# Will this change to a Trainium2 kernel pass its check?

The kernel runs 3 model parts in a row (glmedge, zamba, falcon3) on the 8 cores of one Trainium2 chip. It is written with Tile and Bass and kept as a source tree under src/, which a build step joins into one file. The check builds it, runs it in the instruction-level simulator with the race detector on, and compares the outputs with a reference. The source before the change passes.

## The change

~~~diff
--- a/src/common/pipeline.py
+++ b/src/common/pipeline.py
@@ -2,12 +2,12 @@
     def __init__(self, k):
         self.k, self.nc, self.turn = k, k.nc, 0
         self.filled, self.by_act, self.by_dve = (k.tc.alloc_semaphore(f"pipe_{name}") for name in ("filled", "by_act", "by_dve"))
-    def piece(self, products, used, evacuate=None):
+    def piece(self, products, used, evacuate=None, shared=False):
         self.turn += 1
         done = {}
         with self.k.tc.tile_critical(name=f"pipe_{self.turn}", done=done) as section:
             for bank, stationary, moving, first, last in products:
-                matmul = self.nc.tensor.matmul(bank, stationary, moving, start=first, stop=last)
+                matmul = self.nc.tensor.matmul(bank, stationary, moving, start=first, stop=last, skip_group_check=shared)
             matmul.then_inc(self.filled, 1)
             done[self.filled, 1] = used
             if evacuate:
--- a/src/glmedge/qkv.py
+++ b/src/glmedge/qkv.py
@@ -1,16 +1,22 @@
 from src.common.types import ACT, BF16, F32, KT, P
 from src.glmedge.plan import QK, V
+EACH = 4
 def project(k, g, i):
-    nc = k.nc
+    nc, pipe, factor = k.nc, k.pipe, g.factor[i]
     bank, _ = k.arena.pair("qkv")
-    for n in range(KT):
-        x = k.exchange.operand(i, n)
-        for at, w in ((slice(0, 256), g.wq), (slice(256, 384), g.wk), (slice(384, 512), g.wv)):
-            first, last = n == 0 and at.start == 0, n == KT - 1 and at.stop == 512
-            k.stream.mark = nc.tensor.matmul(bank[:, at], x, w[n], start=first, stop=last, skip_group_check=True).ins.name
-        yield 512
-    g.qk[i] = k.arena.tile(QK, [P, 384], F32, "qk", i)
-    nc.scalar.activation(g.qk[i][:], bank[:, :384], ACT.Copy, scale=g.factor[i][:])
-    g.v[i] = k.arena.tile(V, [P, P], BF16, "v", i)
-    nc.vector.tensor_scalar_mul(g.v[i][:], bank[:, 384:512], g.factor[i][:])
+    qk, v = g.qk[i], g.v[i] = k.arena.tile(QK, [P, 384], F32, "qk", i), k.arena.tile(V, [P, P], BF16, "v", i)
+    parts = ((slice(0, 256), g.wq), (slice(256, 384), g.wk), (slice(384, 512), g.wv))
+    def evacuate():
+        pipe.act(lambda: nc.scalar.activation(qk[:], bank[:, :384], ACT.Copy, scale=factor[:]))
+        pipe.dve(lambda: nc.vector.tensor_scalar_mul(v[:], bank[:, 384:512], factor[:]))
+        return {(pipe.by_act, 1): [qk], (pipe.by_dve, 1): [v, bank, factor]}
+    for first in range(0, KT, EACH):
+        products = [
+            (bank[:, at], k.exchange.operand(i, n), w[n], n == 0 and at.start == 0, n == KT - 1 and at.stop == 512)
+            for n in range(first, first + EACH) for at, w in parts
+        ]
+        used = [k.exchange.b[i], *(t for _, w in parts for t in w.tiles_of(first, first + EACH))]
+        last = first + EACH == KT
+        pipe.piece(products, used if last else [*used, bank], evacuate if last else None, shared=True)
+        yield 512 * EACH
 
--- a/src/glmedge/wo.py
+++ b/src/glmedge/wo.py
@@ -1,18 +1,22 @@
 from src.common.residual import ROUNDED, X1, send_turned
 from src.common.types import ALU, BF16, F32, KT, OWN, P
+EACH = 8
 def attention_out(k, g, i, side=False):
-    nc = k.nc
+    nc, pipe = k.nc, k.pipe
     bank = k.arena.wide("wo") if side else k.arena.pair("wo")[0]
-    for n in range(KT):
-        mixed = k.exchange.a[i][:, n // 2, n % 2 * P : n % 2 * P + P]
-        k.stream.mark = nc.tensor.matmul(bank[:, :OWN], mixed, g.wo[n], start=n == 0, stop=n == KT - 1).ins.name
+    rounded = g.rounded[i] = k.arena.tile(ROUNDED, [P, OWN], BF16, "x1_bf16", i)
+    x1 = g.x1[i] = k.arena.tile(X1, [P, OWN], F32, "x1", i)
+    def evacuate():
+        for out in (rounded, x1):
+            pipe.dve(lambda: nc.vector.tensor_tensor(out[:], bank[:, :OWN], g.x_own[:, i, :], ALU.add))
+        return {(pipe.by_dve, 1): [rounded], (pipe.by_dve, 2): [x1, bank, g.x_own]}
+    for first in range(0, KT, EACH):
+        mixed = lambda n: k.exchange.a[i][:, n // 2, n % 2 * P : n % 2 * P + P]
+        products = [(bank[:, :OWN], mixed(n), g.wo[n], n == 0, n == KT - 1) for n in range(first, first + EACH)]
+        used, last = [k.exchange.a[i], *g.wo.tiles_of(first, first + EACH)], first + EACH == KT
+        pipe.piece(products, used if last else [*used, bank], evacuate if last else None)
         if not side:
-            yield OWN
-    rounded = k.arena.tile(ROUNDED, [P, OWN], BF16, "x1_bf16", i)
-    nc.vector.tensor_tensor(rounded[:], bank[:, :OWN], g.x_own[:, i, :], ALU.add)
-    g.rounded[i] = rounded
-    g.x1[i] = k.arena.tile(X1, [P, OWN], F32, "x1", i)
-    nc.vector.tensor_tensor(g.x1[i][:], bank[:, :OWN], g.x_own[:, i, :], ALU.add)
+            yield OWN * EACH
 def second_norm(k, g, i):
     yield 900
     send_turned(k, i, g.rounded[i], k.vectors.own("g_m"))
--- a/src/zamba/inproj.py
+++ b/src/zamba/inproj.py
@@ -1,8 +1,10 @@
 from src.common.exchange import sums
 from src.common.norms import rstd_of_parts
-from src.common.types import ALU, BF16, F32, KT, P, WIDTH
+from src.common.tables import SILU
+from src.common.types import ACT, ALU, BF16, F32, KT, P, WIDTH
 from src.zamba.config import CHANNELS, EPS, HEADS, TAPS
 from src.zamba.plan import DIAGONAL, FACTOR_ROW, SILU_Z, TILES_U
+EACH = 4
 def factors(k, z, i):
     nc = k.nc
     factor = z.factor[i] = z.stat(i)
@@ -17,39 +19,42 @@
         nc.tensor.matmul(bank[:, :P], k.consts.ones[:], diagonal[:, part, :], start=part == 0, stop=part == 1)
     z.row[i] = k.arena.tile(FACTOR_ROW, [P, P], F32, "factor_row", i)
     nc.scalar.copy(z.row[i][:], bank[:, :P])
-def to_tokens(k, z, i, row, tiles):
-    count = tiles.stop - tiles.start
-    raw = z.u_bank[i][tiles.start // (TILES_U - 1)][:, : count * P].rearrange("p (m f) -> p m f", m=count)
+def to_tokens(k, z, i, bank, tiles):
+    count, pipe = tiles.stop - tiles.start, k.pipe
+    raw = bank[:, : count * P].rearrange("p (m f) -> p m f", m=count)
     out = z.u[:, tiles, TAPS - 1 + i * P : TAPS - 1 + i * P + P]
-    k.nc.vector.tensor_tensor(out, raw, row[:].unsqueeze(1).to_broadcast([P, count, P]), ALU.mult)
+    row = z.row[i][:].unsqueeze(1).to_broadcast([P, count, P])
+    pipe.dve(lambda: k.nc.vector.tensor_tensor(out, raw, row, ALU.mult))
+    return {(pipe.by_dve, 1): [z.u, bank, z.row[i]]}
 def project_steps_and_states(k, z, i):
-    nc = k.nc
     z.u_bank[i] = [k.arena.main(n, f"u{n}") for n in range(2)]
-    bank = z.u_bank[i][1]
+    bank, x = z.u_bank[i][1], lambda n: k.exchange.operand(i, n)
     z.steps[i] = bank[:, P : P + HEADS]
-    for n in range(KT):
-        k.stream.mark = nc.tensor.matmul(z.steps[i], k.exchange.operand(i, n), z.wdt[:, n, :], start=n == 0, stop=n == KT - 1).ins.name
-        yield 50
-    for n in range(KT):
-        k.stream.mark = nc.tensor.matmul(bank[:, :P], z.wbc[:, n, :], k.exchange.operand(i, n), start=n == 0, stop=n == KT - 1).ins.name
-        yield P
-    to_tokens(k, z, i, z.row[i], slice(TILES_U - 1, TILES_U))
+    k.pipe.piece([(z.steps[i], x(n), z.wdt[:, n, :], n == 0, n == KT - 1) for n in range(KT)], [k.exchange.b[i], z.wdt, bank])
+    yield 50 * KT
+    states = [(bank[:, :P], z.wbc[:, n, :], x(n), n == 0, n == KT - 1) for n in range(KT)]
+    k.pipe.piece(states, [k.exchange.b[i], z.wbc], lambda: to_tokens(k, z, i, bank, slice(TILES_U - 1, TILES_U)))
+    yield P * KT
 def project_values(k, z, i, tiles):
     bank = z.u_bank[i][0]
     for m in tiles:
-        for n in range(KT):
-            w = z.wval[n, m * P : m * P + P]
-            to = bank[:, m * P : m * P + P]
-            k.stream.mark = k.nc.tensor.matmul(to, w, k.exchange.operand(i, n), start=n == 0, stop=n == KT - 1).ins.name
-            yield P
-    if m == TILES_U - 2:
-        to_tokens(k, z, i, z.row[i], slice(0, TILES_U - 1))
+        w = lambda n: z.wval[n, m * P : m * P + P]
+        products = [(bank[:, m * P : m * P + P], w(n), k.exchange.operand(i, n), n == 0, n == KT - 1) for n in range(KT)]
+        used, last = [k.exchange.b[i], *z.wval.tiles], m == TILES_U - 2
+        k.pipe.piece(products, used if last else [*used, bank], (lambda: to_tokens(k, z, i, bank, slice(0, TILES_U - 1))) if last else None)
+        yield P * KT
 def project_gate(k, z, i):
-    bank = k.arena.main(2, "z")
-    for n in range(KT):
-        to = bank[:, :CHANNELS]
-        k.stream.mark = k.nc.tensor.matmul(to, k.exchange.operand(i, n), z.wz[n], start=n == 0, stop=n == KT - 1).ins.name
-        yield CHANNELS
-    z.silu_z[i] = k.arena.tile(SILU_Z, [P, CHANNELS], BF16, "silu_z", i)
-    k.tables.silu(z.silu_z[i][:], bank[:, :CHANNELS], scale=z.factor[i][:])
+    bank, factor, pipe = k.arena.main(2, "z"), z.factor[i], k.pipe
+    silu_z = k.arena.tile(SILU_Z, [P, CHANNELS], BF16, "silu_z", i)
+    def evacuate():
+        pipe.act(lambda: k.nc.scalar.activation(silu_z[:], bank[:, :CHANNELS], ACT.Silu, scale=factor[:]))
+        return {(pipe.by_act, 1): [silu_z, bank, factor]}
+    for first in range(0, KT, EACH):
+        products = [(bank[:, :CHANNELS], k.exchange.operand(i, n), z.wz[n], n == 0, n == KT - 1) for n in range(first, first + EACH)]
+        used, last = [k.exchange.b[i], *z.wz.tiles_of(first, first + EACH)], first + EACH == KT
+        if last:
+            k.tables.use(SILU)
+        pipe.piece(products, used if last else [*used, bank], evacuate if last else None)
+        yield CHANNELS * EACH
+    z.silu_z[i] = silu_z
 
--- a/src/zamba/out.py
+++ b/src/zamba/out.py
@@ -15,13 +15,12 @@
     sum_squares(nc, square[:], gated[:].rearrange("p (s c) -> p s c", s=2), partial[:, :2, :OWN])
     nc.vector.tensor_copy(sums(partial[:]), square[:].unsqueeze(1).to_broadcast([P, CORES, 1]))
 def project_out(k, z, i):
-    nc, partial, mix_t = k.nc, z.partial, z.mix_t[i]
+    pipe, partial, mix_t = k.pipe, z.partial, z.mix_t[i]
     for c in range(4):
-        bank, copy = k.arena.main(2 + c % 2, "zout"), (nc.vector.tensor_copy if c % 2 else nc.scalar.copy)
-        for m in range(4):
-            w = z.wo[m, slice(512 * c, 512 * c + 512)]
-            k.stream.mark = nc.tensor.matmul(bank[:], mix_t[:, m, :], w, start=m == 0, stop=m == 3).ins.name
-            yield 512
-        copy(partial[:, 2 * c : 2 * c + 2, :OWN], bank[:].rearrange("p (s c) -> p s c", s=2))
+        bank, out = k.arena.main(2 + c % 2, "zout"), partial[:, 2 * c : 2 * c + 2, :OWN]
+        products = [(bank[:], mix_t[:, m, :], z.wo[m, slice(512 * c, 512 * c + 512)], m == 0, m == 3) for m in range(4)]
+        evacuate = lambda: pipe.copy_out(c % 2, out, bank[:].rearrange("p (s c) -> p s c", s=2), [bank, partial])
+        pipe.piece(products, [mix_t, *z.wo.tiles], evacuate)
+        yield 512 * 4
     k.exchange.scatter(("a", i), k.exchange.a[i][:], partial[:])
 
~~~

## Review

The diff moves the projection matmuls of qkv.py, wo.py, inproj.py and out.py into the piece method of src/common/pipeline.py and adds a shared flag there. How does piece order its matmuls, evacuations and semaphores, and what do act, dve and copy_out do with their counts?

~~~text
$ cat -n src/common/pipeline.py | sed -n '1,60p'
1	class Pipeline:
2	    def __init__(self, k):
3	        self.k, self.nc, self.turn = k, k.nc, 0
4	        self.filled, self.by_act, self.by_dve = (k.tc.alloc_semaphore(f"pipe_{name}") for name in ("filled", "by_act", "by_dve"))
5	    def piece(self, products, used, evacuate=None):
6	        self.turn += 1
7	        done = {}
8	        with self.k.tc.tile_critical(name=f"pipe_{self.turn}", done=done) as section:
9	            for bank, stationary, moving, first, last in products:
10	                matmul = self.nc.tensor.matmul(bank, stationary, moving, start=first, stop=last)
11	            matmul.then_inc(self.filled, 1)
12	            done[self.filled, 1] = used
13	            if evacuate:
14	                done |= evacuate()
15	        self.k.stream.mark = section.name
16	    def act(self, emit):
17	        self.nc.scalar.wait_ge(self.filled, 1)
18	        emit().then_inc(self.by_act, 1)
19	    def dve(self, emit, after_act=0):
20	        self.nc.vector.wait_ge(self.filled, 1)
21	        if after_act:
22	            self.nc.vector.wait_ge(self.by_act, after_act)
23	        emit().then_inc(self.by_dve, 1)
24	    def copy_out(self, on_dve, out, bank, finished):
25	        (self.dve if on_dve else self.act)(lambda: (self.nc.vector.tensor_copy if on_dve else self.nc.scalar.copy)(out, bank))
26	        return {(self.by_dve if on_dve else self.by_act, 1): finished}
~~~

Piece increments filled once after its last matmul, and act and dve wait for filled at 1, with done mapping counts to tiles; no clear is visible there. The diff allocates qk, v, rounded, x1 and silu_z through k.arena before the matmuls and moves bank use into sections. How does src/common/arena.py place tiles and banks and end their lives?

~~~text
$ cat -n src/common/arena.py | sed -n '1,75p'
1	from typing import NamedTuple
2	from concourse.bass import MemoryType
3	from src.common.types import BF16, F32, P
4	REGIONS = {
5	    "gate_up": 49152,
6	    "down": 24576,
7	    "qkv": 16384,
8	    "wo": 8192,
9	    "zin": 37120,
10	    "ring_a": 3 * 4128,
11	    "ring_b": 3 * 4128,
12	    "small_x": 1024,
13	    "const": 4288,
14	    "resid": 6784,
15	    "partial": 2 * 4128,
16	    "temp_a": 9216,
17	    "temp_b": 23072,
18	}
19	BANK = 2048
20	class Place(NamedTuple):
21	    region: str
22	    offset: int
23	    size: int = 0
24	    copies: int = 1
25	    def at(self, i):
26	        return START[self.region] + self.offset + (i % self.copies) * self.size
27	def starts():
28	    at, out = 0, {}
29	    for name, size in REGIONS.items():
30	        assert size % 32 == 0, name
31	        out[name] = at
32	        at += size
33	    return out
34	START = starts()
35	class Arena:
36	    MAIN, SIDE, SINGLE = (0, 2), (4,), (6, 7)
37	    def __init__(self, tc, stack):
38	        self.sbuf = stack.enter_context(tc.sbuf_pool(name="arena", bufs=1))
39	        self.psum = stack.enter_context(tc.psum_pool(name="banks", bufs=1))
40	        self.turn = {self.MAIN: 0, self.SIDE: 0, self.SINGLE: 0}
41	    def tile(self, place, shape, dtype, name, i=0):
42	        width = 4 if dtype == F32 else 2
43	        for n in shape[1:]:
44	            width *= n
45	        end = place.offset + (place.size * place.copies if place.size else width)
46	        assert end <= REGIONS[place.region] and (not place.size or width <= place.size), (name, end, width)
47	        return self.sbuf.tile(list(shape), dtype, name=f"{name}_{i}", offset=place.at(i))
48	    def _banks(self, name, slots, size, dtype):
49	        self.turn[slots] += 1
50	        at = slots[(self.turn[slots] - 1) % len(slots)] * BANK
51	        return self.psum.tile([P, size // (4 if dtype == F32 else 2)], dtype, name=name, offset=at)
52	    def pair(self, name):
53	        self.turn[self.MAIN] += 1
54	        at = self.MAIN[(self.turn[self.MAIN] - 1) % len(self.MAIN)]
55	        return [self.psum.tile([P, 512], F32, name=f"{name}_{n}", offset=(at + n) * BANK) for n in range(2)]
56	    def main(self, n, name):
57	        return self.psum.tile([P, 512], F32, name=name, offset=n * BANK)
58	    def wide(self, name):
59	        return self._banks(name, self.SIDE, 2 * BANK, F32)
60	    def single(self, name, dtype=F32):
61	        return self._banks(name, self.SINGLE, BANK, dtype)
~~~

Piece passes its done dictionary to tile_critical, yet nothing printed shows how that section starts, clears its semaphores or handles tiles missing from done. Where in lib/concourse are tile_critical and its done argument defined?

~~~text
$ grep -rnE 'tile_critical|\bdone\b' lib/concourse
(library or docs, not printed)
~~~

arena.py lines 19 to 57 put tiles at fixed offsets, and the first bank of a pair alternates between 0 and 2. The grep in lib/concourse pointed to tile_rust.pyi line 849 for tile_critical with done. The new qkv.py lists bank and factor under by_dve 1 although act also reads both: what does the section promise for a tile listed at one count?

~~~text
$ cat -n lib/concourse/tile_rust.pyi | sed -n '845,924p'
(library or docs, not printed)
~~~

Those stub lines gave the signature of tile_critical and no promise for done. The new qkv.py reads bank by act and dve but lists bank and factor at by_dve 1 alone. Where does docs describe the done argument, its counts, and the tiles that two engines use?

~~~text
$ grep -rnE 'tile_critical|done=' docs
(library or docs, not printed)
~~~

The grep pointed to docs/trainium-docs/programming-models/02-tile.md lines 118 to 160; by line 147, a tile listed under more than one key counts as done once each of those values has been reached, and the values are counted from where the section begins. How does the page treat a tile listed at one count while another engine still uses it, and two writes of one engine inside a section?

~~~text
$ cat -n docs/trainium-docs/programming-models/02-tile.md | sed -n '116,176p'
(library or docs, not printed)
~~~

The page showed that a listed tile counts as finished for Tile once its listed values are reached, and that the kernel has to list true ones. Hazards: bank and factor in qkv.py listed at by_dve 1 while act reads them; early tiles over live bytes; the Silu table between use and activation; tiles_of lists. Who else takes these banks, places and methods?

~~~text
$ grep -rnE 'arena\.(pair|main)\(|pipe\.|after_act|def tiles_of|tables\.use|Place\(|attention_out|qkv\.project|project\(|g\.qk\[|factor\[i\] =' src
src/schedule.py:21:        loom.weave(qkv.project(k, g, i), norm, *attend)
src/schedule.py:31:    loom.weave(wo.attention_out(k, g, 0))
src/schedule.py:36:    loom.weave(wo.attention_out(k, g, 1), attend[2])
src/schedule.py:41:        yield from wo.attention_out(k, g, 2, side=True)
src/common/arena.py:20:class Place(NamedTuple):
src/common/stream.py:42:            at = Place(place.region, place.offset + first * columns * 2)
src/common/stream.py:57:    def tiles_of(self, first, last):
src/common/consts.py:4:AT = {name: Place("const", 256 * i) for i, name in enumerate(("ident", "upto", "after", "ones", "hide"))}
src/common/consts.py:5:EPSILONS = Place("const", 256 * len(AT))
src/common/vectors.py:4:RAW, TURNED, ROW, SPREAD = Place("const", 1344), Place("const", 1600), Place("const", 1728), Place("const", 2304)
src/common/vectors.py:5:PAIRS_RAW, PAIRS = Place("const", 4160), Place("const", 4192)
src/common/exchange.py:4:RING_A, RING_B = Place("ring_a", 0, 4128, 3), Place("ring_b", 0, 4128, 3)
src/common/exchange.py:5:SMALL = Place("small_x", 0)
src/common/pipeline.py:19:    def dve(self, emit, after_act=0):
src/common/pipeline.py:21:        if after_act:
src/common/pipeline.py:22:            self.nc.vector.wait_ge(self.by_act, after_act)
src/common/residual.py:6:X1, ROUNDED, X2, X3 = Place("resid", 0, 1024, TILES), Place("resid", 3072, 512, TILES), Place("resid", 3072), Place("resid", 0)
src/common/residual.py:7:SENT, JUNK = Place("resid", 4608, 544, TILES), Place("resid", 6240)
src/common/residual.py:8:PARTIAL, TOTAL = Place("partial", 0, 4128, 2), Place("temp_a", 8192)
src/zamba/inproj.py:8:    factor = z.factor[i] = z.stat(i)
src/zamba/inproj.py:27:    z.u_bank[i] = [k.arena.main(n, f"u{n}") for n in range(2)]
src/zamba/inproj.py:48:    bank = k.arena.main(2, "z")
src/zamba/plan.py:6:WZ, WVAL, WBC, WDT, WO = Place("zin", 0), Place("zin", 16384), Place("zin", 32768), Place("zin", 36864), Place("qkv", 0)
src/zamba/plan.py:7:SKIP, FACTORS = Place("const", 3936), Place("const", 4064, 32, TILES)
src/zamba/plan.py:8:U, INTER, TAPS_D, SKIP_D = (Place("temp_b", at) for at in (0, 3872, 14592, 19712))
src/zamba/plan.py:9:VAL_T, GATED = Place("temp_b", 4896), Place("temp_b", 4896)
src/zamba/plan.py:10:PUT, GET = Place("temp_b", 5920, 256, TILES), Place("temp_b", 6688)
src/zamba/plan.py:11:VAL_DT, MIX_T, DECAYED = Place("temp_b", 6944), Place("temp_b", 6944), Place("temp_b", 7968, 1024, 2)
src/zamba/plan.py:12:STEPS, FADE, CROSS = Place("temp_b", 10016), Place("temp_b", 10016), Place("temp_b", 12064)
src/zamba/plan.py:13:FACTOR_ROW, DIAGONAL, DECAYS = Place("temp_b", 12832, 512, 2), Place("temp_b", 13856), Place("temp_b", 14368)
src/zamba/plan.py:14:SILU_Z, SMALL, STATS = Place("temp_b", 20736, 1024, 2), Place("temp_b", 22784, 32, 5), Place("temp_b", 14464, 32, 4)
src/zamba/out.py:20:        bank, copy = k.arena.main(2 + c % 2, "zout"), (nc.vector.tensor_copy if c % 2 else nc.scalar.copy)
src/glmedge/prologue.py:26:    total = g.factor[i] = g.stat(i)
src/glmedge/mlp.py:17:    banks = {half: [k.arena.main(2 * half + n, "gate_up") for n in range(2)] for half in halves}
src/glmedge/mlp.py:24:            pipe.act(lambda: nc.scalar.activation(silu[half][:], gate[:, :HALF], ACT.Silu, scale=factor[:]))
src/glmedge/mlp.py:26:            pipe.dve(lambda: nc.vector.scalar_tensor_tensor(out, up[:, :HALF], factor[:], silu[half][:], ALU.mult, ALU.mult), after_act=count)
src/glmedge/mlp.py:28:        return {(pipe.by_act, len(halves)): [], (pipe.by_dve, len(halves)): finished}
src/glmedge/mlp.py:36:            pipe.piece(products, used + [bank for half in halves for bank in banks[half]])
src/glmedge/mlp.py:38:            k.tables.use(SILU_SET)
src/glmedge/mlp.py:39:            pipe.piece(products, used, evacuate)
(71 lines in all)
~~~

The grep showed qkv.project and attention_out called in src/schedule.py from line 21, and mlp.py line 26 is a dve use with after_act, which the new qkv.py omits. Bank order and early allocation depend on what is traced between. In which order does src/schedule.py interleave projections, attention and attention_out, and which user of the pair comes next?

~~~text
$ cat -n src/schedule.py | sed -n '1,80p'
1	from concourse import mybir
2	from src.common.weave import Side, drain
3	from src.falcon3 import chain as falcon3_chain, keys, rope as falcon3_rope
4	from src.falcon3.plan import Falcon3
5	from src.glmedge import attention, finish as glmedge_finish, mlp, prologue, qkv, wo
6	from src.glmedge.plan import Glmedge
7	from src.zamba import chain, finish as zamba_finish, inproj, out
8	from src.zamba.plan import Zamba
9	ENGINES = {getattr(mybir.EngineType, name) for name in ("PE", "Activation", "DVE", "Pool", "SP")}
10	def loads(k, g, z, f):
11	    g.load_first()
12	    g.load_rest()
13	    for layer in (g, z, f):
14	        layer.load_vectors()
15	def attention_part(k, g):
16	    loom, due = k.loom, k.exchange.due
17	    loom.weave(prologue.first_norm(k, g, 0))
18	    attend = []
19	    for i in range(3):
20	        norm = Side(prologue.first_norm(k, g, i + 1) if i < 2 else iter(()))
21	        loom.weave(qkv.project(k, g, i), norm, *attend)
22	        drain(norm)
23	        if i == 0:
24	            g.load_own()
25	            k.vectors.load()
26	        attend.append(Side(attention.attend(k, g, i)))
27	    loom.until(lambda: attend[1].done, *attend[:2])
28	    loom.reach(due["a", 0])
29	    k.vectors.turn()
30	    k.stream.release(4)
31	    loom.weave(wo.attention_out(k, g, 0))
32	    norm = Side(wo.second_norm(k, g, 0))
33	    loom.until(lambda: norm.done, norm, attend[2])
34	    k.stream.release(4)
35	    loom.reach(due["a", 1], attend[2])
36	    loom.weave(wo.attention_out(k, g, 1), attend[2])
37	    norm = Side(wo.second_norm(k, g, 1))
38	    loom.until(lambda: norm.done and attend[2].done, norm, attend[2])
39	    def last_tile():
40	        yield k.exchange.left(("a", 2)) + 5000
41	        yield from wo.attention_out(k, g, 2, side=True)
42	        yield from wo.second_norm(k, g, 2)
43	    return Side(last_tile())
44	def mlp_part(k, g, z, f, last):
45	    loom = k.loom
46	    first, second = Side(mlp.factor(k, g, 0)), Side(mlp.factor(k, g, 1))
47	    loom.until(lambda: first.done, first, last)
48	    k.stream.need("gate and up")
49	    loom.stream.wait = 0
50	    loom.weave(mlp.gate_up(k, g, 0, (0, 1)), second, last)
51	    k.read_rank()
52	    z.load_weights()
53	    loom.until(lambda: last.done and second.done, second, last)
54	    z.make_constants()
55	    f.make_constants()
56	    sides, keys_0 = [], Side(keys.turn_keys(k, f, 0), 8000)
57	    for i in range(3):
58	        turned = Side(mlp.turn_hidden(k, g, i), 3000)
59	        if i < 2:
60	            loom.until(lambda: i + 1 in g.factor_m, *sides)
61	            loom.weave(mlp.gate_up(k, g, i + 1, (0,)), turned, keys_0, *sides)
62	        else:
63	            drain(keys_0)
64	            z.start()
65	            loom.until(lambda: 0 in z.row, *sides)
66	            k.stream.need("values")
67	            loom.weave(inproj.project_steps_and_states(k, z, 0), turned, *sides)
68	            loom.weave(inproj.project_values(k, z, 0, (0, 1)), turned, *sides)
69	        loom.until(lambda: turned.done, turned, *sides)
70	        k.stream.need("down")
71	        k.stream.rate = 190.0
72	        loom.weave(mlp.down(k, g, i), *sides)
73	        sides.append(Side(finished(k, g, z, i)))
74	        if i == 0:
75	            factor = Side(mlp.factor(k, g, 2))
76	            sides.append(factor)
77	        if i < 2:
78	            loom.weave(mlp.gate_up(k, g, i + 1, (1,)), keys_0, *sides)
79	    return sides
80	def finished(k, g, z, i):
~~~

Not yet shown: the users of the pair banks beyond the lines printed, since the last list stopped short. The new qkv.py takes arena.pair and allocates qk and v early. Which lines of src/glmedge take a bank from pair, wide or single, use g.qk, g.v or g.factor, or place tiles in QK and V?

~~~text
$ grep -rnE 'arena\.|g\.(qk|v|factor)\[|Place\(' src/glmedge
src/glmedge/prologue.py:12:        bank = k.arena.single("x_t", BF16)[:].rearrange("p (n f) -> p n f", n=8)
src/glmedge/prologue.py:26:    total = g.factor[i] = g.stat(i)
src/glmedge/prologue.py:27:    junk = k.arena.tile(PARTIAL, [P, WIDTH], BF16, "squares", i)
src/glmedge/mlp.py:17:    banks = {half: [k.arena.main(2 * half + n, "gate_up") for n in range(2)] for half in halves}
src/glmedge/mlp.py:18:    silu = {half: k.arena.tile(SILU, [P, HALF], BF16, "silu", half) for half in halves}
src/glmedge/mlp.py:20:        g.hid[i, half] = k.arena.tile(HID, [P, HALF], BF16, "hid", 2 * i + half)
src/glmedge/mlp.py:42:    g.hid_t[i] = k.arena.tile(HID_T, [P, BLOCKS, P], BF16, "hid_t", i)
src/glmedge/mlp.py:44:        bank = k.arena.single("hid_t", BF16)[:].rearrange("p (n f) -> p n f", n=8)
src/glmedge/mlp.py:51:    partial = k.arena.tile(PARTIAL, [P, CORES, OWN + 2], BF16, "partial", i)
src/glmedge/mlp.py:53:        bank = k.arena.main(2 + c % 2 if c < 2 or i == TILES - 1 else c % 2, "down")
src/glmedge/rope.py:7:    heads = g.qk[i][:].rearrange("p (h e) -> p h e", h=3)
src/glmedge/rope.py:8:    out = k.arena.tile(TURNED_QK, [P, 384], BF16, "qk_turned", i)
src/glmedge/rope.py:15:        t = k.arena.tile(place, [P, 3, 32, 2], F32, name, i)
src/glmedge/rope.py:24:    bank = k.arena.single("qk_t", BF16)[:].rearrange("p (n f) -> p n f", n=8)
src/glmedge/rope.py:26:    q_t = k.arena.tile(Q_T, [P, 2, P], BF16, "q_t", i)
src/glmedge/plan.py:6:WQ, WK, WV = Place("qkv", 0), Place("qkv", 8192), Place("qkv", 12288)
src/glmedge/plan.py:7:WO, GATE, UP, DOWN = Place("wo", 0), Place("gate_up", 0), Place("gate_up", 24576), Place("down", 0)
src/glmedge/plan.py:8:X, X_OWN = Place("down", 0, 4096, TILES), Place("zin", 32768)
src/glmedge/plan.py:9:COS, SIN, GAIN, GAIN_RAW = (Place("const", at) for at in (3456, 3648, 3840, 3904))
src/glmedge/plan.py:10:STATS, FACTORS = Place("temp_b", 14080, 32, 16), Place("const", 4064, 32, TILES)
src/glmedge/plan.py:11:QK, TURNED_QK, BY_COS, BY_SIN = (Place("temp_b", at) for at in (0, 1536, 2304, 3072))
src/glmedge/plan.py:12:V, K_T, Q_T = Place("temp_b", 3840, 256, TILES), Place("temp_b", 4608), Place("temp_b", 5376, 512, 2)
src/glmedge/plan.py:13:PROBS, PROBS_T, MIXED = Place("temp_b", 6400, 1536, 2), Place("temp_b", 9472, 1536, 2), Place("temp_b", 12544, 512, TILES)
src/glmedge/plan.py:14:SILU, HID, HID_T = Place("temp_a", 0, 768, 2), Place("temp_a", 1536, 768, 4), Place("temp_a", 4608, 1536, 2)
src/glmedge/plan.py:19:        tile = k.arena.tile
src/glmedge/plan.py:31:        return self.k.arena.tile(place, [P, width], F32, "stat", n)
src/glmedge/plan.py:36:        raw = k.arena.tile(GAIN_RAW, [P, KT], BF16, "gain_raw")
src/glmedge/plan.py:37:        self.gain = k.arena.tile(GAIN, [P, KT], F32, "gain")
src/glmedge/finish.py:8:        g.all_x2 = k.arena.tile(X2, [P, TILES, OWN], BF16, "x2")
src/glmedge/attention.py:10:    scores = k.arena.wide("scores")[:].rearrange("p (h s) -> p h s", h=HEADS)
src/glmedge/attention.py:14:    probs = k.arena.tile(PROBS, [P, HEADS, 384], BF16, "probs", i)
src/glmedge/attention.py:25:    bank = k.arena.single("probs_t", BF16)[:].rearrange("p (n f) -> p n f", n=8)
src/glmedge/attention.py:27:    probs_t = k.arena.tile(PROBS_T, [P, 6, P], BF16, "probs_t", i)
src/glmedge/attention.py:30:    mix = k.arena.single("mix")
src/glmedge/attention.py:33:        nc.tensor.matmul(mix[:, : 2 * P], g.v[s][:], both, start=s == 0, stop=s == i)
src/glmedge/attention.py:34:    mixed = k.arena.tile(MIXED, [P, 2 * P], BF16, "mixed", i)
src/glmedge/wo.py:5:    bank = k.arena.wide("wo") if side else k.arena.pair("wo")[0]
src/glmedge/wo.py:11:    rounded = k.arena.tile(ROUNDED, [P, OWN], BF16, "x1_bf16", i)
src/glmedge/wo.py:14:    g.x1[i] = k.arena.tile(X1, [P, OWN], F32, "x1", i)
src/glmedge/qkv.py:5:    bank, _ = k.arena.pair("qkv")
(44 lines in all)
~~~

The schedule puts attend 0 beside project 1 from line 21, and plan.py line 11 gives QK one place at temp_b offset 0 without copies, so new qk_1 shares the bytes of qk_0 and is allocated before the matmuls. What does the Tile page say of a tile allocated at an offset over a tile with later traced uses?

~~~text
$ grep -rnE 'offset=|released tile|tile.?release|after (its|the) release|same bytes|overlapping tile|older tile' docs/trainium-docs/programming-models/02-tile.md
(library or docs, not printed)
~~~

The Tile page, at line 48, ties the wait to a tile's first write, so early allocation of qk_1 alone waits for nothing. The bank of qkv 0 comes back at qkv 2 by pair; by_dve does not cover act's read, so another order on PE must. How does src/common/weave.py, imported by the schedule, advance attend 0 beside project 1?

~~~text
$ cat -n src/common/weave.py | sed -n '1,80p'
1	COLUMNS_PER_NS = 1.5
2	class Side:
3	    def __init__(self, steps, wait=0):
4	        self.steps, self.wait, self.done = steps, wait, False
5	    def pass_time(self, ns):
6	        self.wait -= ns
7	        while not self.done and self.wait <= 0:
8	            wait = next(self.steps, None)
9	            self.done, self.wait = wait is None, wait or 0
10	    def drain(self):
11	        for _ in self.steps:
12	            pass
13	        self.done = True
14	def drain(*sides):
15	    for side in sides:
16	        side.drain()
17	class Loom:
18	    def __init__(self):
19	        self.clock, self.stream = 0, None
20	    def _pass_time(self, ns, sides):
21	        self.clock += ns
22	        for side in sides:
23	            side.pass_time(ns)
24	    def weave(self, main, *sides):
25	        for columns in main:
26	            ns = columns / COLUMNS_PER_NS
27	            self._pass_time(ns, sides)
28	            self.stream.pass_time(ns)
29	    def until(self, ready, *sides):
30	        while not ready():
31	            self._pass_time(250, sides)
32	    def reach(self, time, *sides):
33	        self.until(lambda: self.clock >= time, *sides)
~~~

weave.py lines 25 to 27 advance the sides after each yield of the projection, and a side runs its next step once its wait is spent. rope.py lines 7 to 24 read g.qk and then take the bank qk_t. How many waits stand ahead of the first PE instruction of rope, and which engine reads qk_0 before it?

~~~text
$ cat -n src/glmedge/rope.py | sed -n '1,45p'
1	from src.common.transposes import turn
2	from src.common.types import ALU, BF16, F32, P
3	from src.glmedge.config import TURNED
4	from src.glmedge.plan import BY_COS, BY_SIN, Q_T, TURNED_QK
5	def rotate(k, g, i):
6	    nc = k.nc
7	    heads = g.qk[i][:].rearrange("p (h e) -> p h e", h=3)
8	    out = k.arena.tile(TURNED_QK, [P, 384], BF16, "qk_turned", i)
9	    to = out[:].rearrange("p (h e) -> p h e", h=3)
10	    nc.vector.tensor_copy(to[:, :, TURNED:], heads[:, :, TURNED:])
11	    pairs = heads[:, :, :TURNED].rearrange("p h (j two) -> p h j two", two=2)
12	    to = to[:, :, :TURNED].rearrange("p h (j two) -> p h j two", two=2)
13	    by = []
14	    for place, table, name in ((BY_COS, g.cos, "by_cos"), (BY_SIN, g.sin, "by_sin")):
15	        t = k.arena.tile(place, [P, 3, 32, 2], F32, name, i)
16	        angle = table[:, i, :].unsqueeze(1).unsqueeze(3).to_broadcast([P, 3, 32, 2])
17	        nc.vector.tensor_tensor(t[:], pairs, angle, ALU.mult)
18	        by.append(t)
19	    nc.vector.tensor_tensor(to[:, :, :, 0], by[0][:, :, :, 0], by[1][:, :, :, 1], ALU.subtract)
20	    nc.vector.tensor_tensor(to[:, :, :, 1], by[0][:, :, :, 1], by[1][:, :, :, 0], ALU.add)
21	    return out
22	def to_dimensions(k, g, i, out):
23	    nc = k.nc
24	    bank = k.arena.single("qk_t", BF16)[:].rearrange("p (n f) -> p n f", n=8)
25	    turn(nc, k.consts, bank, [out[:, h * P : h * P + P] for h in range(3)])
26	    q_t = k.arena.tile(Q_T, [P, 2, P], BF16, "q_t", i)
27	    nc.vector.tensor_copy(q_t[:], bank[:, :2, :])
28	    nc.vector.tensor_copy(g.k_t[:, i * P : i * P + P], bank[:, 2, :])
29	    return q_t
~~~

rope.py lines 10 to 20 show DVE reading qk_0; its transposes at line 25 follow in to_dimensions, but the waits ahead of both are not in those lines. The bank and factor entries of qkv.py therefore stay unproven as safe, since neither is listed under by_act 1, the count that act's read increments. Does the check report that read as unordered?

## Verdict

1. The change moves the projections into tile_critical sections with done. By the Tile page, lines 118 and 147 to 168, Tile puts no waits of its own between the instructions of a body, and an access behind the section that depends on what the body did with a listed tile waits for the listed counts, which the kernel has to get right.
2. Before, qkv.py used ordinary instructions, so Tile tracked both readers of bank. Now act reads bank columns 0 to 383 and dve reads 384 to 511 of one 512-column F32 tile, one BANK of 2048 bytes (arena.py lines 19 and 55). In the body both wait for filled at 1 (pipeline.py lines 17 and 20). after_act is left at 0, so by_dve says nothing of act.
3. bank and factor are listed under by_dve 1 alone. The first bank of a pair alternates between 0 and 2, so qkv 2 rewrites the bank of qkv 0, and wo 0 that of qkv 1, on by_dve alone. rope.py lines 10 to 25 may order PE indirectly through qk; the steps between were not read, so this stays open. Whether two engines may read one bank unordered is also open.
4. Early allocation of QK, a single place: the Tile page, line 48, ties the wait to the first write, so allocation alone closes nothing off. V, ROUNDED and X1 have a copy per tile.
5. wo, project_gate and project_out list bank at the count of its reader. The bodies of tiles_of and tables.use were not read and stay open.
6. The qkv list weighs most: likely a data race on the bank between act and another engine.

Forecast: data race.

## The check

~~~text
tile_stack_glmedge_zamba_falcon3.py: 48 modules, 1583 lines
E   concourse.bass_interp.WorkerRaceCondition: Worker process crashed during simulation: 1 (exit code 1), 2 (exit code 1), 3 (exit code 1), 4 (exit code 1), 5 (exit code 1), 6 (exit code 1), 7 (exit code 1), 8 (exit code 1)
E   Worker 1 raised bass_rust.PsumBankConflict: PSUM bank conflict (core 0): Activation READ(qkv_0_299) and the earlier DVE READ(qkv_0_299) both use PSUM bank 0, partitions 0-31, and nothing orders them: the earlier instruction is DVE instruction #10 and engine Activation is only synchronized with DVE instructions through #8. Two engines may not access one 2048-byte PSUM bank within the same 32-partition quadrant at the same time, reads included and whether or not their bytes overlap (here partitions 0-127 on DVE and 0-127 on Activation): the bank is one single-ported RAM per partition and the hardware does not arbitrate. On trn2 the NEFF runs to completion and NRT reports TRAINIUM_NC_ERROR_TYPE_PSUM_COLLISION (NRT_EXEC_COMPLETED_WITH_ERR, code 1004), a colliding read can return corrupted data and a colliding Activation or DVE write is mostly dropped; measured for every pairing of a PE write, an Activation read or write and a DVE read or write in one block, clean across quadrants and across banks. Order the two with a semaphore wait, or put them on different banks. (neuron-cc's sched
E   Prior Instruction I-380 : DVE TensorScalarPtr wait:S[Activation_88]>=11 out=[dt.bfloat16@v_0_302_set:[[128, 128], [1, 128]]] in=[dt.float32@qkv_0_299_set+384:[[512, 128], [1, 128]], dt.float32@stat_0_292_set:[[1, 128], [1, 1]]] op0=AluOpType.mult reverse0=False op1=AluOpType.bypass reverse1=False apply_transpose=False is_tensor_scalar_addr=False is_scalar_tensor_tensor=False is_tensor_tensor_scan=False negate_second_output=False  update:S[pipe_by_dve]++1 layer=timed_kernel
E   Current Instruction I-378 : ACT Activation wait:S[pipe_filled]>=3 out=[dt.float32@qk_0_301_set:[[384, 128], [1, 384]]] in=[dt.float32@qkv_0_299_set:[[512, 128], [1, 384]], 0, dt.float32@stat_0_292_set:[[1, 128], [1, 1]], 0] func=ActivationFunctionType.Copy  update:S[pipe_by_act]++1 layer=timed_kernel
E   Prior READ AP: PhysicalAccessPattern(ap=[[512, 128], [1, 128]], offset=384, dtype=dt.float32, dynamic_ap_info=None, memref='qkv_0_299', memsetref='qkv_0_299_set', shape_register=None, bass_ap=None)
E   Current READ AP: PhysicalAccessPattern(ap=[[512, 128], [1, 384]], offset=0, dtype=dt.float32, dynamic_ap_info=None, memref='qkv_0_299', memsetref='qkv_0_299_set', shape_register=None, bass_ap=None)
E   Prior Instruction Traceback:
E     File "test_sim_stack_glmedge_zamba_falcon3.py", line 1161, in test_tile_stack_glmedge_zamba_falcon3
E       _rtest()
E     File "test_sim_stack_glmedge_zamba_falcon3.py", line 867, in test_tile_stack_glmedge_zamba_falcon3
E       _ret = tile_stack_glmedge_zamba_falcon3_kernel(tc, ins, outs)
E     File "src/main.py:18, in tile_stack_glmedge_zamba_falcon3_kernel
E       schedule__run(common_kernel__Kernel(tc, ins, outs, stack))
E     File "src/schedule.py:130, in schedule__run
E       sides = schedule__mlp_part(k, g, z, f, schedule__attention_part(k, g))
E     File "src/schedule.py:21, in schedule__attention_part
E       loom.weave(glmedge_qkv__project(k, g, i), norm, *attend)
E     File "src/common/weave.py:25, in weave
E       for columns in main:
E     File "src/glmedge/qkv.py:20, in glmedge_qkv__project
E       pipe.piece(products, used if last else [*used, bank], evacuate if last else None, shared=True)
E     File "src/common/pipeline.py:14, in piece
E       done |= evacuate()
E     File "src/glmedge/qkv.py:11, in evacuate
E       pipe.dve(lambda: nc.vector.tensor_scalar_mul(v[:], bank[:, 384:512], factor[:]))
E     File "src/common/pipeline.py:23, in dve
E       emit().then_inc(self.by_dve, 1)
E     File "src/glmedge/qkv.py:11, in <lambda>
E       pipe.dve(lambda: nc.vector.tensor_scalar_mul(v[:], bank[:, 384:512], factor[:]))
E   Current Instruction Traceback:
E     File "test_sim_stack_glmedge_zamba_falcon3.py", line 1161, in test_tile_stack_glmedge_zamba_falcon3
E       _rtest()
E     File "test_sim_stack_glmedge_zamba_falcon3.py", line 867, in test_tile_stack_glmedge_zamba_falcon3
E       _ret = tile_stack_glmedge_zamba_falcon3_kernel(tc, ins, outs)
E     File "src/main.py:18, in tile_stack_glmedge_zamba_falcon3_kernel
E       schedule__run(common_kernel__Kernel(tc, ins, outs, stack))
E     File "src/schedule.py:130, in schedule__run
E       sides = schedule__mlp_part(k, g, z, f, schedule__attention_part(k, g))
E     File "src/schedule.py:21, in schedule__attention_part
E       loom.weave(glmedge_qkv__project(k, g, i), norm, *attend)
...
E       emit().then_inc(self.by_act, 1)
E     File "src/glmedge/qkv.py:10, in <lambda>
E       pipe.act(lambda: nc.scalar.activation(qk[:], bank[:, :384], common_types__ACT.Copy, scale=factor[:]))
E   (The other workers' errors are in this exception's `raised`, and on stderr.)
1 failed
~~~

## Finding the cause

The check answered that act's read is unordered: it names a PSUM bank conflict between the ACT and DVE reads of qkv_0 in bank 0. That is the shared-bank question left open, in qkv.py lines 10 and 11. Does a wait of dve for by_act at 1 cure it?

The message is PsumBankConflict: the Activation read of qkv_0 and the earlier DVE read of qkv_0 both use PSUM bank 0, and nothing orders them. The activation of src/glmedge/qkv.py line 10 reads columns 0 to 383 and the tensor_scalar_mul of line 11 reads columns 384 to 511 of one 2048-byte bank. In the section both follow filled at 1 (src/common/pipeline.py lines 17 and 20), so they may run at once. Line 11 of the change sets this off: it calls pipe.dve without after_act, and Tile adds no waits between the body's instructions. The list of line 12 also gives bank and factor at by_dve 1 alone, which says nothing of act's read until dve itself waits for by_act.

~~~diff
--- a/src/glmedge/qkv.py
+++ b/src/glmedge/qkv.py
@@ -8,7 +8,7 @@
     parts = ((slice(0, 256), g.wq), (slice(256, 384), g.wk), (slice(384, 512), g.wv))
     def evacuate():
         pipe.act(lambda: nc.scalar.activation(qk[:], bank[:, :384], ACT.Copy, scale=factor[:]))
-        pipe.dve(lambda: nc.vector.tensor_scalar_mul(v[:], bank[:, 384:512], factor[:]))
+        pipe.dve(lambda: nc.vector.tensor_scalar_mul(v[:], bank[:, 384:512], factor[:]), after_act=1)
         return {(pipe.by_act, 1): [qk], (pipe.by_dve, 1): [v, bank, factor]}
     for first in range(0, KT, EACH):
         products = [
~~~

The DVE read of the qkv bank now follows the Activation read through by_act at 1, so the conflict on bank 0 goes and by_dve 1 becomes a true value for bank and factor. The check likely passes, since wo, project_gate and project_out each evacuate a bank by one engine.

~~~text
tile_stack_glmedge_zamba_falcon3.py: 48 modules, 1583 lines
Relative error of output 0 in the simulator: 4.297e-03
Relative error of output 1 in the simulator: 6.472e-03
Relative error of output 2 in the simulator: 7.220e-03
1 passed
~~~

## Why

In src/glmedge/qkv.py the change put two reads of one qkv bank into one section: the activation on columns 0 to 383, the tensor_scalar_mul on 384 to 511. In src/common/pipeline.py act and dve each waited for filled at 1, and after_act stayed 0, so neither read waited for the other. The check stopped with PsumBankConflict for these reads of qkv_0 in bank 0; with after_act=1 alone added, it passed. The verdict gave most weight to the list and forecast a data race; the message named the two reads, and whether two engines may read one bank unordered had been left open. The added wait also puts act's read before by_dve 1, so whether the list alone would fail is not isolated.

The two reads of one bank failed unordered in one section, and held as ordinary instructions and with dve behind by_act.

Read before the verdict: src/common/pipeline.py:1-60, src/common/arena.py:1-75, lib/concourse/tile_rust.pyi:845-924, docs/trainium-docs/programming-models/02-tile.md:116-176, src/schedule.py:1-80, src/common/weave.py:1-80, src/glmedge/rope.py:1-45.
